# Will this change to a Trainium2 kernel pass its check?

The kernel runs 3 model parts in a row (ditxl, bertb, codegen350) on the 8 cores of one Trainium2 chip. It is written with Tile and Bass and kept as a source tree under src/, which a build step joins into one file. The check builds it, runs it in the instruction-level simulator with the race detector on, and compares the outputs with a reference. The source before the change passes.

## The change

~~~diff
--- a/src/main.py
+++ b/src/main.py
@@ -20,6 +20,28 @@
     spec["codegen350_v_past"] = (None, ALL, None, None)
     return spec
 def tile_stack_ditxl_bertb_codegen350_kernel(tc, ins, outs):
+    nc = tc.nc
+    BF, F32 = mybir.dt.bfloat16, mybir.dt.float32
+    with nc.sbuf_tensor("zslab", [128, 4096], BF) as slab, nc.psum_tensor("zps", [128, 512], F32) as ps:
+        a = nc.alloc_sbuf_tensor_at("za", [128, 128], BF, offset=16512)
+        b = nc.alloc_sbuf_tensor_at("zb", [128, 128], BF, offset=16512 + 256)
+        c = nc.alloc_sbuf_tensor_at("zc", [128, 128], F32, offset=16512 + 512)
+        d = nc.alloc_sbuf_tensor_at("zd", [128, 8, 128], BF, offset=16512 + 1024)
+        e = nc.alloc_sbuf_tensor_at("ze", [128, 128], F32, offset=16512 + 1024 + 2048)
+        s1, s2, s3, s4, s5, s6 = (tc.alloc_semaphore(f"zs{i}") for i in range(6))
+        with tc.tile_critical(name="zt"):
+            nc.vector.memset(a[:], 1.0)
+            nc.vector.tensor_copy(b[:], a[:]).then_inc(s1, 1)
+            nc.tensor.wait_ge(s1, 1)
+            nc.tensor.matmul(ps[:, 0:128], a[:], b[:], start=True, stop=True).then_inc(s2, 1)
+            nc.scalar.wait_ge(s2, 1)
+            nc.scalar.copy(c[:], ps[:, 0:128])
+            nc.scalar.mul(e[:], c[:], 2.0).then_inc(s3, 1)
+            nc.gpsimd.wait_ge(s1, 1)
+            nc.gpsimd.remote_dma_broadcast_einops(d[:], b[:], s4, s5, repeat="R p f -> S p R f")
+            nc.vector.wait_ge(s4, 16)
+            nc.vector.tensor_copy(a[:], d[:, 3, :]).then_inc(s6, 1)
+            nc.gpsimd.wait_ge(s5, 16)
     env = Env(tc, ins, outs)
     y0 = ditxl(env)
     env.release()
~~~

## Review

The change adds a hand-written prologue at the top of the kernel function in src/main.py, with its own SBUF addresses, six semaphores and a remote broadcast. What does src/main.py hold around that place, and what runs right after it?

~~~text
$ cat -n src/main.py | sed -n '1,70p'
1	import concourse.bass as bass
2	from concourse import mybir
3	from src.common.env import Env
4	from src.ditxl.layer import ditxl
5	from src.bertb.layer import bertb
6	from src.codegen350.layer import codegen350
7	ALL = ("core_a", "core_b", "hbm")
8	def input_shard_spec():
9	    spec = {}
10	    for n in ("q", "k", "v"):
11	        spec["ditxl_w_" + n] = (None, ALL)
12	        spec["ditxl_b_" + n] = (ALL,)
13	        spec["codegen350_w_" + n] = (None, ALL)
14	    for layer in ("ditxl", "codegen350"):
15	        spec[layer + "_w_up"] = (None, ALL)
16	        spec[layer + "_b_up"] = (ALL,)
17	        spec[layer + "_w_down"] = (ALL, None)
18	    spec["codegen350_w_o"] = (ALL, None)
19	    spec["codegen350_k_past"] = (None, ALL, None, None)
20	    spec["codegen350_v_past"] = (None, ALL, None, None)
21	    return spec
22	def tile_stack_ditxl_bertb_codegen350_kernel(tc, ins, outs):
23	    env = Env(tc, ins, outs)
24	    y0 = ditxl(env)
25	    env.release()
26	    y1 = bertb(env, y0)
27	    env.release()
28	    codegen350(env, y1)
29	    env.release()
30	    env.close()
~~~

The diff uses a remote broadcast with two semaphores and waits of 16 on each. Where do the libraries and their stubs define this broadcast, the fixed-address allocation and the critical section?

~~~text
$ grep -rnE 'def (remote_dma_broadcast_einops|remote_dma_broadcast|alloc_sbuf_tensor_at|tile_critical|alloc_semaphore|sbuf_tensor|psum_tensor|alloc_sbuf_tensor)\b' lib/concourse
(library or docs, not printed)
~~~

src/main.py line 23 creates Env directly after the prologue, and line 24 runs ditxl. The definitions were found in lib/concourse/bass.py line 811, tile.py line 952, tile_rust.pyi lines 734 and 849, and bass_core_rust.pyi from line 284 to 1551. What does bass.py say about the meaning and completion of the two semaphores of the broadcast?

~~~text
$ cat -n lib/concourse/bass.py | sed -n '805,884p'
(library or docs, not printed)
~~~

The bass.py lines only forward the broadcast and do not show completion. Open hazards: writing za from zd is ordered after the matmul read of za by no printed wait; same-engine RAW on za and zc; aliases and reuse of zslab and zps; counts reaching s3, s4, s5, s6; peer writes into zd before its space is free; gpsimd blocking. What does tile_critical order?

~~~text
$ cat -n lib/concourse/tile_rust.pyi | sed -n '845,910p'
(library or docs, not printed)
~~~

Which pages of docs speak of a critical section, of raw allocation at an offset, and of what the race detector counts as an order between engines?

~~~text
$ grep -rnE 'tile_critical|alloc_sbuf_tensor_at|race detector|same engine|same-engine|in-order|local_sem|remote_sem' docs
(library or docs, not printed)
~~~

The stub does not say what tile_critical orders; the Tile page does: by line 118 Tile puts no waits between the instructions of a body, those of a single engine included. docs/trainium-docs/programming-models/02-tile.md was pointed to at lines 118 to 170. What do those lines say of entry, exit, aliases and the broadcast's remote writes?

~~~text
$ cat -n docs/trainium-docs/programming-models/02-tile.md | sed -n '114,176p'
(library or docs, not printed)
~~~

The Vector engine page was pointed to at line 325 of docs/trainium-docs/engines/02-vector-engine.md. Is a dependent pair on one compute engine with no semaphore between them safe, and does the race detector report it?

~~~text
$ cat -n docs/trainium-docs/engines/02-vector-engine.md | sed -n '318,334p'
(library or docs, not printed)
~~~

Which library lines describe the number of increments to each semaphore and the race rules for same-engine accesses in relaxed ordering?

~~~text
$ grep -rnE 'relaxed.order|relaxed ordering|same engine.*(race|order)|local_sem.*(16|count|inc)|remote_sem.*(16|count|inc)' lib/concourse
(library or docs, not printed)
~~~

The Tile page says that Tile puts no waits between a body's instructions. The Vector page reports stale reads, measured on trn2 in the default relaxed ordering mode, for certain pairs of consecutive Vector ops with no semaphore between them. Whether the detector reports such a pair they did not show. The increment search points to tile.py line 647; the search for definitions had found the broadcast at stub line 284. In bass_core_rust.pyi, how is the broadcast counted, and what must be ordered before it?

~~~text
$ cat -n lib/concourse/bass_core_rust.pyi | sed -n '284,360p'
(library or docs, not printed)
~~~

The stub lines only give signatures, so counts and required order stay open. tile.py was pointed to at lines 632 to 677. How many increments does a broadcast make on each semaphore, and what must precede a send?

~~~text
$ cat -n lib/concourse/tile.py | sed -n '622,700p'
(library or docs, not printed)
~~~

Which other lines of src use raw sends, critical sections, hand-placed memory or own semaphores that could meet the new prologue?

~~~text
$ grep -rnE 'remote_|tile_critical|alloc_sbuf_tensor|sbuf_tensor\(|psum_tensor\(|alloc_semaphore|collective|\.barrier' src
src/common/env.py:62:        with tc.collective(replica_groups=GROUPS, shared_outs=[every], sems=1) as cc:
src/common/env.py:64:            inc = cc.remote_dma_broadcast_einops(every, mine, remote_sem=recv, **how)
~~~

Which lines of the race detector's stub state its treatment of two accesses on one engine, or of two engines that no wait orders?

~~~text
$ grep -rnE 'engine|order|WAR|RAW|happens' lib/concourse/race_detector.pyi
(library or docs, not printed)
~~~

The race detector stub showed a rule for unordered engines on a PSUM bank, and src/common/env.py line 64 is the one send of src; neither gave the same-engine rule nor the increments per broadcast. The unordered pair on za is visible in the diff itself. The question for the check is whether a race is reported, or whether a build refusal or a blocked wait comes first.

## Verdict

1. The change puts a tile_critical section ahead of Env in src/main.py; none of its accesses existed before. By 02-tile.md line 118 Tile puts no waits between the instructions of a body, those of a single engine included.
2. Heaviest risk, za: Tensor reads it in the matmul after zs0 (s1), and Vector overwrites it from zd after s4 >= 16. GpSimd issues the broadcast after s1 alone. The matmul's increment of s2 is awaited by Scalar, and no wait on s2 stands on Vector or GpSimd. The overwrite is therefore unordered with the matmul's read. It likely fires as a data race.
3. Vector memset of za, then tensor_copy reading za, has no semaphore; 02-vector-engine.md line 325 reports stale reads, measured on trn2 in the default relaxed ordering mode, for certain pairs of consecutive Vector ops with no semaphore between them. Scalar copy to zc, then mul reading zc, has the same shape. Likely the first races reported; the detector's rule was not read.
4. Offsets: za 16512 to 16768, zb to 17024, zc to 17536, zd to 19584, ze to 20096; they do not overlap each other. Where zslab lies, and which later tiles reuse the bytes, was not read: open, as is a peer's write to zd.
5. Counts: s4 and s5 are waited at 16; the increments per broadcast were not read, so a deadlock is open. s3 and s6 have no wait in the diff.
6. A build refusal of the raw send is open. src/common/env.py lines 62 to 64 send through tc.collective; the local wait on s5 is present.

Forecast: data race.

## The check

~~~text
tile_stack_ditxl_bertb_codegen350.py: 5 modules, 648 lines
E   concourse.bass_interp.WorkerRaceCondition: Worker process crashed during simulation: 1 (exit code 1), 2 (exit code 1), 3 (exit code 1), 4 (exit code 1), 5 (exit code 1), 6 (exit code 1), 7 (exit code 1)
E   Worker 1 raised bass_rust.RaceCondition: Single-core race (core 0)
E   READ(timed_kernel/za_94) without proper synchronization with prior op WRITE(timed_kernel/za_94) which is DVE instruction #1, but this READ is only synchronized with DVE instructions through #0.
E   Prior Instruction I-101 : DVE Memset out=[dt.bfloat16@timed_kernel/za_94_set:[[128, 128], [1, 128]]] mode=Const constant=16256  layer=timed_kernel
E   Current Instruction I-102 : DVE TensorCopy out=[dt.bfloat16@timed_kernel/zb_95_set:[[128, 128], [1, 128]]] in=[dt.bfloat16@timed_kernel/za_94_set:[[128, 128], [1, 128]]]  update:S[zs0]++1 layer=timed_kernel
E   Prior WRITE AP: PhysicalAccessPattern(ap=[[128, 128], [1, 128]], offset=0, dtype=dt.bfloat16, dynamic_ap_info=None, memref='timed_kernel/za_94', memsetref='timed_kernel/za_94_set', shape_register=None, bass_ap=None)
E   Current READ AP: PhysicalAccessPattern(ap=[[128, 128], [1, 128]], offset=0, dtype=dt.bfloat16, dynamic_ap_info=None, memref='timed_kernel/za_94', memsetref='timed_kernel/za_94_set', shape_register=None, bass_ap=None)
E   Shadow view of prior WRITE:4
E   Shadow view of current READ:4
E   Prior Instruction Traceback:
E     File "test_sim_stack_ditxl_bertb_codegen350.py", line 1161, in test_tile_stack_ditxl_bertb_codegen350
E       _rtest()
E     File "test_sim_stack_ditxl_bertb_codegen350.py", line 867, in test_tile_stack_ditxl_bertb_codegen350
E       _ret = tile_stack_ditxl_bertb_codegen350_kernel(tc, ins, outs)
E     File "src/main.py:33, in tile_stack_ditxl_bertb_codegen350_kernel
E       nc.vector.memset(a[:], 1.0)
E   Current Instruction Traceback:
E     File "test_sim_stack_ditxl_bertb_codegen350.py", line 1161, in test_tile_stack_ditxl_bertb_codegen350
E       _rtest()
E     File "test_sim_stack_ditxl_bertb_codegen350.py", line 867, in test_tile_stack_ditxl_bertb_codegen350
E       _ret = tile_stack_ditxl_bertb_codegen350_kernel(tc, ins, outs)
E     File "src/main.py:34, in tile_stack_ditxl_bertb_codegen350_kernel
E       nc.vector.tensor_copy(b[:], a[:]).then_inc(s1, 1)
E   caused by RuntimeError: in instruction I-102: OpDebugInfo(OpDebugInfoData { op_name: None, tensorizer_id: None, filename: Some("tile_stack_ditxl_bertb_codegen350.py"), lineno: Some(630), bass_funcname: Some("tile_stack_ditxl_bertb_codegen350_kernel"), kernel_name: Some("test_tile_stack_ditxl_bertb_codegen350:timed_kernel"), 
E   (The other workers' errors are in this exception's `raised`, and on stderr.)
1 failed
~~~

## Finding the cause

The result shows a data race, and the detector does report the same-engine pair: src/main.py line 34 reads za after the memset of line 33 with no semaphore. What text does src/main.py now hold for the whole section, for exact edits?

~~~text
$ cat -n src/main.py | sed -n '20,52p'
20	    spec["codegen350_v_past"] = (None, ALL, None, None)
21	    return spec
22	def tile_stack_ditxl_bertb_codegen350_kernel(tc, ins, outs):
23	    nc = tc.nc
24	    BF, F32 = mybir.dt.bfloat16, mybir.dt.float32
25	    with nc.sbuf_tensor("zslab", [128, 4096], BF) as slab, nc.psum_tensor("zps", [128, 512], F32) as ps:
26	        a = nc.alloc_sbuf_tensor_at("za", [128, 128], BF, offset=16512)
27	        b = nc.alloc_sbuf_tensor_at("zb", [128, 128], BF, offset=16512 + 256)
28	        c = nc.alloc_sbuf_tensor_at("zc", [128, 128], F32, offset=16512 + 512)
29	        d = nc.alloc_sbuf_tensor_at("zd", [128, 8, 128], BF, offset=16512 + 1024)
30	        e = nc.alloc_sbuf_tensor_at("ze", [128, 128], F32, offset=16512 + 1024 + 2048)
31	        s1, s2, s3, s4, s5, s6 = (tc.alloc_semaphore(f"zs{i}") for i in range(6))
32	        with tc.tile_critical(name="zt"):
33	            nc.vector.memset(a[:], 1.0)
34	            nc.vector.tensor_copy(b[:], a[:]).then_inc(s1, 1)
35	            nc.tensor.wait_ge(s1, 1)
36	            nc.tensor.matmul(ps[:, 0:128], a[:], b[:], start=True, stop=True).then_inc(s2, 1)
37	            nc.scalar.wait_ge(s2, 1)
38	            nc.scalar.copy(c[:], ps[:, 0:128])
39	            nc.scalar.mul(e[:], c[:], 2.0).then_inc(s3, 1)
40	            nc.gpsimd.wait_ge(s1, 1)
41	            nc.gpsimd.remote_dma_broadcast_einops(d[:], b[:], s4, s5, repeat="R p f -> S p R f")
42	            nc.vector.wait_ge(s4, 16)
43	            nc.vector.tensor_copy(a[:], d[:, 3, :]).then_inc(s6, 1)
44	            nc.gpsimd.wait_ge(s5, 16)
45	    env = Env(tc, ins, outs)
46	    y0 = ditxl(env)
47	    env.release()
48	    y1 = bertb(env, y0)
49	    env.release()
50	    codegen350(env, y1)
51	    env.release()
52	    env.close()
~~~

Does check.log show other workers' race messages?

~~~text
$ grep -rnE 'zs[0-9]|zslab|z[abcde]_|zps|[Ww]arn|RaceCondition' check.log
33:bass_rust.RaceCondition: Single-core race (core 5)
81:bass_rust.RaceCondition: Single-core race (core 1)
129:bass_rust.RaceCondition: Single-core race (core 0)
177:bass_rust.RaceCondition: Single-core race (core 2)
225:bass_rust.RaceCondition: Single-core race (core 3)
273:bass_rust.RaceCondition: Single-core race (core 6)
321:bass_rust.RaceCondition: Single-core race (core 4)
(55 lines in all)
~~~

Where in lib/concourse do raw sends outside a collective wait for an arrival, and how many increments per send do those lines expect with eight cores?

~~~text
$ grep -rnE 'def remote_sem_inc|wait_ge\(.*(remote|recv)|remote_sem.*\b16\b|2 \* .*(num_cores|group_size)' lib/concourse
(library or docs, not printed)
~~~

src/common/env.py line 62 was shown to hold the kernel's collective. How does that file place its tiles and its broadcast, and what follows the prologue first?

~~~text
$ cat -n src/common/env.py | sed -n '1,75p'
1	import concourse.bass as bass
2	from concourse import mybir
3	from concourse.masks import make_identity
4	from contextlib import ExitStack
5	BF, F32 = mybir.dt.bfloat16, mybir.dt.float32
6	ALU, ACT, AX = mybir.AluOpType, mybir.ActivationFunctionType, mybir.AxisListType
7	GROUPS = [list(range(8))]
8	class Env:
9	    def __init__(self, tc, ins, outs):
10	        self.tc, self.nc, self.ins, self.outs = tc, tc.nc, ins, outs
11	        self.stack, self.layer = ExitStack(), ExitStack()
12	        nc = self.nc
13	        self.pid = nc.partition_id()
14	        self.const = self.stack.enter_context(tc.tile_pool(name="const", bufs=1))
15	        self.ps2 = self.stack.enter_context(tc.tile_pool(name="ps2", bufs=2, space=bass.MemoryType.PSUM))
16	        self.ps1 = self.stack.enter_context(tc.tile_pool(name="ps1", bufs=2, space=bass.MemoryType.PSUM))
17	        c = self.const
18	        self.ident = c.tile([128, 128], BF, name="ident")
19	        make_identity(nc, self.ident[:])
20	        self.ones = c.tile([128, 128], BF, name="ones")
21	        nc.vector.memset(self.ones[:], 1.0)
22	        self.inv = {}
23	        for d in (1152, 768, 1024):
24	            self.inv[d] = c.tile([128, 128], F32, name=f"inv{d}")
25	            nc.vector.memset(self.inv[d][:], 1.0 / d)
26	        self.eps = {}
27	        for e in (1e-6, 1e-5):
28	            self.eps[e] = c.tile([128, 1], F32, name=f"eps{e}".replace("-", "m"))
29	            nc.vector.memset(self.eps[e][:], e)
30	    def rstd(self, out, var, eps):
31	        self.nc.scalar.activation(out, var, ACT.Ln, bias=self.eps[eps][:])
32	        self.nc.scalar.activation(out, out, ACT.Exp, scale=-0.5)
33	    def close(self):
34	        self.stack.close()
35	    def release(self):
36	        self.layer.close()
37	        self.layer = ExitStack()
38	    def big(self, dt=F32, shape=(128, 1024)):
39	        return self.ps2.tile(list(shape), dt, name="big")
40	    def bank(self, shape, dt=F32, tag="bank"):
41	        return self.ps1.tile(list(shape), dt, name=tag)
42	    def columns(self, pool, name, vecs):
43	        nc = self.nc
44	        total = sum(v.shape[0] // 128 for v in vecs)
45	        rows = pool.tile([total, 128], BF, name=name + "_rows")
46	        at = 0
47	        for v in vecs:
48	            n = v.shape[0] // 128
49	            nc.sync.dma_start(rows[at : at + n, :], v.rearrange("(n p) -> n p", p=128))
50	            at += n
51	        ps = self.bank([128, total], BF, tag="stat")
52	        nc.tensor.transpose(ps[:, :total], rows[:], self.ident[:total, :total])
53	        cols = pool.tile([128, total], F32, name=name)
54	        nc.vector.tensor_copy(cols[:], ps[:, :total])
55	        return cols
56	    def gather(self, every, mine, pattern):
57	        self._xchg(every, mine, repeat=pattern)
58	    def alltoall(self, every, mine, pattern):
59	        self._xchg(every, mine, rearrange=pattern)
60	    def _xchg(self, every, mine, **how):
61	        tc = self.tc
62	        with tc.collective(replica_groups=GROUPS, shared_outs=[every], sems=1) as cc:
63	            (recv,) = cc.sems
64	            inc = cc.remote_dma_broadcast_einops(every, mine, remote_sem=recv, **how)
65	            cc.wait_inc(recv, inc, acquire=[every])
66	    def norm_t(self, pool, r, chunks, d, eps, sums=None):
67	        nc = self.nc
68	        C, T = r.shape[1], r.shape[2]
69	        sums = list(range(C)) if sums is None else sums
70	        mean = self.bank([128, T], tag="stat")
71	        for i, k in enumerate(sums):
72	            nc.tensor.matmul(mean[:], self.inv[d][:], r[:, k, :], start=i == 0, stop=i == len(sums) - 1)
73	        c = pool.tile([128, C, T], BF, name="ln_c")
74	        nc.vector.tensor_tensor(c[:], r, mean[:].unsqueeze(1).to_broadcast([128, C, T]), ALU.subtract)
75	        sq = pool.tile([128, C, T], BF, name="ln_sq")
~~~

The printed lines of check.log show a single-core RaceCondition on each of the cores 0 to 6. Env opens its pools after the section. Does the section pass once the two same-engine pairs and the overwrite of za have waits?

The message names the read of za by the Vector tensor_copy at src/main.py line 34 (I-102) against the Vector memset at line 33 (I-101). That read is synchronized with Vector instructions through #0, and the memset is #1. The added section set it off: Tile puts no waits between the instructions of a tile_critical body, those of a single engine included, and the memset increments no semaphore. The same gap stands between the Scalar copy into zc at line 38 and the mul that reads zc at line 39. A third one is the Vector write of za at line 43, which no wait orders after the matmul's read at line 36, because s2 is awaited by Scalar alone. The patch has the memset increment s6, the copy increment s3, and Vector wait for s2.

~~~diff
--- a/src/main.py
+++ b/src/main.py
@@ -30,15 +30,18 @@
         e = nc.alloc_sbuf_tensor_at("ze", [128, 128], F32, offset=16512 + 1024 + 2048)
         s1, s2, s3, s4, s5, s6 = (tc.alloc_semaphore(f"zs{i}") for i in range(6))
         with tc.tile_critical(name="zt"):
-            nc.vector.memset(a[:], 1.0)
+            nc.vector.memset(a[:], 1.0).then_inc(s6, 1)
+            nc.vector.wait_ge(s6, 1)
             nc.vector.tensor_copy(b[:], a[:]).then_inc(s1, 1)
             nc.tensor.wait_ge(s1, 1)
             nc.tensor.matmul(ps[:, 0:128], a[:], b[:], start=True, stop=True).then_inc(s2, 1)
             nc.scalar.wait_ge(s2, 1)
-            nc.scalar.copy(c[:], ps[:, 0:128])
+            nc.scalar.copy(c[:], ps[:, 0:128]).then_inc(s3, 1)
+            nc.scalar.wait_ge(s3, 1)
             nc.scalar.mul(e[:], c[:], 2.0).then_inc(s3, 1)
             nc.gpsimd.wait_ge(s1, 1)
             nc.gpsimd.remote_dma_broadcast_einops(d[:], b[:], s4, s5, repeat="R p f -> S p R f")
+            nc.vector.wait_ge(s2, 1)
             nc.vector.wait_ge(s4, 16)
             nc.vector.tensor_copy(a[:], d[:, 3, :]).then_inc(s6, 1)
             nc.gpsimd.wait_ge(s5, 16)
~~~

The race on za between the memset and the tensor_copy should be gone, and the check likely passes. What remains open is whether s4 and s5 reach exactly 16, and whether later tiles on the bytes of zslab are ordered after the section.

~~~text
tile_stack_ditxl_bertb_codegen350.py: 5 modules, 651 lines
Relative error of output 0 in the simulator: 2.429e-03
Relative error of output 1 in the simulator: 5.664e-03
Relative error of output 2 in the simulator: 7.348e-03
1 passed
~~~

The fix was run again with one part left out at a time (lines of the changed kernel):
- src/main.py:33: needed; without it: E   concourse.bass_interp.WorkerRaceCondition: Worker process crashed during simulation: 1 (exit code 1), 2 (exit code 1), 3 (exit code 1), 4 (exit code 1), 5 (exit code 1), 6 (exit code 1), 7 (exit c
- src/main.py:38: needed; without it: E   concourse.bass_interp.WorkerRaceCondition: Worker process crashed during simulation: 1 (exit code 1), 2 (exit code 1), 3 (exit code 1), 4 (exit code 1), 5 (exit code 1), 6 (exit code 1), 7 (exit c
- src/main.py:42: needed; without it: E   concourse.bass_interp.WorkerRaceCondition: Worker process crashed during simulation: 2 (exit code 1), 3 (exit code 1), 5 (exit code 1), 6 (exit code 1), 7 (exit code 1), 8 (exit code 1)

## Why

Tile puts no waits between the instructions of a tile_critical body (02-tile.md, line 118). In the added one, the Vector tensor_copy at src/main.py line 34 read za with no semaphore after the Vector memset at line 33, and the first check raised RaceCondition on that pair. Two more pairs lacked a wait: Scalar's copy and mul on zc, and the matmul's read of za before Vector's overwrite. With waits on s6, s3 and s2 the check passed. Leaving out the part at line 33, 38 or 42 each gave a WorkerRaceCondition; those printed messages are cut before a tensor is named, so they show that each part was needed, not which access raced. In these runs the hand-written section failed when any of these three dependent pairs lacked its wait, and held when all three had one.

Read before the verdict: src/main.py:1-70, lib/concourse/bass.py:805-884, lib/concourse/tile_rust.pyi:845-910, docs/trainium-docs/programming-models/02-tile.md:114-176, docs/trainium-docs/engines/02-vector-engine.md:318-334, lib/concourse/bass_core_rust.pyi:284-360, lib/concourse/tile.py:622-700.
